# Will this change to a Trainium2 kernel pass its check?

The kernel runs 3 model parts in a row (beit, dsv2, gptneo) on the 8 cores of one Trainium2 chip. It is written with Tile and Bass and kept as a source tree under src/, which a build step joins into one file. The check builds it, runs it in the instruction-level simulator with the race detector on, and compares the outputs with a reference. The source before the change passes.

## The change

~~~diff
--- a/src/beit/finish.py
+++ b/src/beit/finish.py
@@ -32,11 +32,11 @@
         if p:
             latents.project(nc, arena, parts(t)[p - 1], d, s, p - 1)
             squares(nc, arena, c, t, s, p - 1)
-            warm(nc, arena, c, SUM[p - 1], 2)
+            warm(nc, arena, c, SUM[p - 1], 1)
+    squares(nc, arena, c, t, s, 3).then_inc(s.pe, 1)
     for last in latents.project(nc, arena, parts(t)[3], d, s, 3):
         last.then_inc(s.pe, 1)
-    squares(nc, arena, c, t, s, 3).then_inc(s.pe, 1)
-    nc.scalar.wait_ge(s.pe, 7)
+    nc.scalar.wait_ge(s.pe, 5)
     inv_root(nc, s, 0, t.rinv[:], arena.bank(6, 64), c.eps6[:], 1.0 / 1024)
     r = d.small[0:64, 0:1]
     inv_root(nc, s, 2, r, arena.bank(7, 1, rows=64), c.eps6[0:64, :], 1.0 / 1024)
--- a/src/beit/out_proj.py
+++ b/src/beit/out_proj.py
@@ -6,6 +6,7 @@
 from src.common.order import NUMBER
 from src.common.pe import accumulate, turn
 from src.common.sems import RING
+from src.common.warm import warm
 ALU = mybir.AluOpType
 ACT = mybir.ActivationFunctionType
 def spread(nc, arena, c, bank, row, stop=True):
@@ -54,6 +55,7 @@
     both, gap, var = arena.bank(2, 2), t.small[:, 0:1], t.small[:, 1:2]
     nc.tensor.wait_ge(s.dve, dve)
     nc.tensor.matmul(both, c.halves[:], t.aggr[:, 0, :], start=True, stop=True).then_inc(s.pe, 1)
+    warm(nc, arena, c, 6, 5)
     nc.vector.wait_ge(s.pe, pe + 1)
     nc.vector.tensor_tensor(gap, t.aggr[:, 0, 0:1], both[:, 0:1], ALU.subtract).then_inc(s.dve, 1)
     nc.vector.wait_ge(s.dve, dve + 1)
--- a/src/beit/stages.py
+++ b/src/beit/stages.py
@@ -69,7 +69,7 @@
             k.load(done, "beit.wup", "beit.wdn")
             warm(nc, arena, c, 6, 8)
             at = out_proj.project(nc, arena, c, t, s)
-            warm(nc, arena, c, 6, 8)
+            warm(nc, arena, c, 6, 12)
             at = out_proj.norm(nc, arena, c, t, s, at)
             done.update({(s.act, at[1] - 1): [t.hs0[:]], (s.dve, at[2] - 1): [t.hs1[:]], (s.act, at[1]): [t.hs2[:]], (s.dve, at[2]): [t.hs3[:]]})
             at = out_proj.turn_residual(nc, arena, c, t, s, at)
@@ -84,7 +84,7 @@
         with tc.tile_critical(name="beit_mlp", done=done):
             nc.sync.wait_ge(s.pe, 1)
             k.load(done, "dsv2.lift", "dsv2.wg0")
-            warm(nc, arena, c, 6, 6)
+            warm(nc, arena, c, 6, 1)
             at = mlp.up(nc, arena, c, t, s)
             done[(s.pe, at[0])] = [t.wup[:], *[x[:] for x in mlp.landing(t)]]
             at = mlp.down(nc, arena, t, s, at)
@@ -102,6 +102,8 @@
     done = {}
     with tc.tile_critical(name="beit_end", done=done):
         nc.scalar.preload_act_table_set("natural_log_exp_and_others")
+        nc.sync.wait_ge(s.pe, 1)
+        k.load(done, "dsv2.wg2", "dsv2.wu2")
         at = finish.run(nc, arena, c, t, k.d, s)
         done.update({(s.dve, 2 * p + 1): [y[:]] for p, y in enumerate(finish.parts(t))})
         done[(s.act, 2)] = [t.rinv[:]]
--- a/src/common/order.py
+++ b/src/common/order.py
@@ -3,8 +3,8 @@
     "dsv2.wqr", "beit.wo", "beit.bor", "beit.lsr", "dsv2.cos", "dsv2.sin", "dsv2.grow",
     "beit.wup", "beit.wdn",
     "dsv2.lift", "dsv2.wg0",
+    "dsv2.wg2", "dsv2.wu2",
     "gptneo.k0", "gptneo.k1", "dsv2.wo", "dsv2.wu0",
-    "dsv2.wg2", "dsv2.wu2",
     "dsv2.wg1", "dsv2.wu1", "dsv2.sg1", "dsv2.su1", "dsv2.wd0", "dsv2.wd1", "dsv2.wd2", "dsv2.wd3",
     "gptneo.wq", "gptneo.wk", "gptneo.wv", "gptneo.v0", "gptneo.v1", "gptneo.wo",
 )
--- a/src/dsv2/stages.py
+++ b/src/dsv2/stages.py
@@ -14,7 +14,8 @@
     with tc.collective(replica_groups=EVERY, shared_outs=[x[:] for x in (t.lat, t.mix0, t.mix1)], sems=3) as cc:
         done = {}
         with tc.tile_critical(name="dsv2_entry", done=done):
-            warm(nc, arena, c, 4, 6)
+            nc.sync.wait_ge(s.pe, 3)
+            k.load(done, "gptneo.k0", "dsv2.wu0")
             at = latents.norm(nc, arena, c, t, s)
             query.piece(nc, arena, t, 0)
             query.piece(nc, arena, t, 1)
@@ -25,13 +26,11 @@
             done[(s.dve, at[2])] = [arena.banks[3][:]]
             at = query.last_piece(nc, arena, t, s, at)
             settle(done, s, at, [t.wqc, t.latn, t.ktmp, t.krot, t.kcs, t.small, t.hT, t.rall, t.rq, t.qn, t.qr, t.qtab,
-                                 c.eye, c.ones, c.ones32, c.cols_b, c.eps6, *[arena.banks[i] for i in (1, 2, 4, 7)]])
+                                 c.eye, c.ones32, c.cols_b, c.eps6, *[arena.banks[i] for i in (1, 2, 4, 7)]])
         gather(cc, 2, beit.flat(t.lat), t.lsrc[:].rearrange("p k c -> p (k c)"))
         beit.rows(k)
         done = {}
         with tc.tile_critical(name="dsv2_mix", done=done):
-            nc.sync.wait_ge(s.pe, 1)
-            k.load(done, "gptneo.k0", "dsv2.wu0")
             at = lift.run(nc, arena, c, t, s, k.on_dve)
             at, first = mix.run(nc, arena, c, t, s, at)
             done[(s.act, first)] = [t.mixs0[:]]
@@ -46,8 +45,6 @@
     with tc.collective(replica_groups=EVERY, shared_outs=[x[:] for x in (t.xg0, t.xg1, t.ssall)], sems=4) as cc:
         done = {}
         with tc.tile_critical(name="dsv2_out", done=done):
-            nc.sync.wait_ge(s.pe, 1)
-            k.load(done, "dsv2.wg2", "dsv2.wu2")
             warm(nc, arena, c, 3, 8)
             at = out_proj.run(nc, arena, c, t, s)
             done.update({(s.dve, 1): [t.xgs0[:]], (s.dve, 2): [t.xgs1[:]], (s.dve, 5): [t.xgs2[:]], (s.dve, 7): [t.x2T[:]]})
--- a/src/dsv2/weights.py
+++ b/src/dsv2/weights.py
@@ -53,7 +53,7 @@
     out = arena.bank16(7)
     nc.tensor.wait_ge(s.dve, 1)
     turn(nc, out, (t.cs[:, i, :] for i in range(3)), c.eye).then_inc(s.pe, 1)
-    warm(nc, arena, c, 6, 8)
+    warm(nc, arena, c, 6, 10)
     nc.vector.wait_ge(s.pe, 1)
     nc.vector.tensor_copy(t.gates[:, 0, :], gates)
     nc.vector.tensor_copy(t.gates[0:64, 1, :], gates[0:64, :])
~~~

## Review

The diff reorders squares and project in src/beit/finish.py and lowers the scalar wait from 7 to 5. Which increments of s.pe does the finish stage make, and which of them does that wait count?

~~~text
$ cat -n src/beit/finish.py | sed -n '1,60p'
1	from concourse import mybir
2	from src.common.consts import first_column
3	from src.common.norms import inv_root
4	from src.common.pe import accumulate, empty
5	from src.common.warm import warm
6	from src.dsv2 import latents
7	ALU = mybir.AluOpType
8	SUM, ROWS = (1, 2, 4, 5), (6, 0, 5, 3)
9	def parts(t):
10	    return t.y0p0, t.y0p1, t.y0p2, t.y0p3
11	def piece(nc, arena, c, t, s, p):
12	    ls = first_column("beit_ls_m")
13	    y, part, ks = arena.bank(SUM[p], 128), (t.yall0, t.yall1, t.yall2, t.yall3)[p], slice(2 * p, 2 * p + 2)
14	    own = parts(t)[p]
15	    accumulate(nc, y, ((c.eye[:], part[:, r, :, :]) for r in range(8))).then_inc(s.pe, 1)
16	    nc.vector.wait_ge(s.pe, p + 1)
17	    for k in (2 * p, 2 * p + 1):
18	        last = nc.vector.scalar_tensor_tensor(own[:, k % 2, :], y[:, (k % 2) * 64:(k % 2 + 1) * 64], c.cols_a[:, ls + k:ls + k + 1],
19	                                              t.x1bT[:, k, :], ALU.mult, ALU.add)
20	    last.then_inc(s.dve, 1)
21	    nc.vector.wait_ge(s.dve, 2 * p + 1)
22	    nc.vector.tensor_tensor(t.sq[:, ks, :], own[:], own[:], ALU.mult).then_inc(s.dve, 1)
23	def squares(nc, arena, c, t, s, p):
24	    nc.tensor.wait_ge(s.dve, 2 * p + 2)
25	    for k in (2 * p, 2 * p + 1):
26	        row = nc.tensor.matmul(arena.bank(6, 64), c.ones[:], t.sq[:, k, :], start=k == 0, stop=k == 7)
27	        col = nc.tensor.matmul(arena.bank(7, 1, rows=64), t.sq[:, k, :], c.ones[:, 0:1], start=k == 0, stop=k == 7)
28	    return col
29	def run(nc, arena, c, t, d, s):
30	    for p in range(4):
31	        piece(nc, arena, c, t, s, p)
32	        if p:
33	            latents.project(nc, arena, parts(t)[p - 1], d, s, p - 1)
34	            squares(nc, arena, c, t, s, p - 1)
35	            warm(nc, arena, c, SUM[p - 1], 2)
36	    for last in latents.project(nc, arena, parts(t)[3], d, s, 3):
37	        last.then_inc(s.pe, 1)
38	    squares(nc, arena, c, t, s, 3).then_inc(s.pe, 1)
39	    nc.scalar.wait_ge(s.pe, 7)
40	    inv_root(nc, s, 0, t.rinv[:], arena.bank(6, 64), c.eps6[:], 1.0 / 1024)
41	    r = d.small[0:64, 0:1]
42	    inv_root(nc, s, 2, r, arena.bank(7, 1, rows=64), c.eps6[0:64, :], 1.0 / 1024)
43	    return 7, 4, 8, 0
44	def rows(nc, arena, c, t, pieces, s):
45	    for i, bank in enumerate(ROWS):
46	        tp = arena.bank16(bank)
47	        for k in range(8):
48	            for r in range(2):
49	                last = nc.tensor.transpose(tp[64 * r:64 * r + 64, k * 128:(k + 1) * 128], pieces[k // 2][:, 2 * i + r, k % 2, :], c.eye[:])
50	        last.then_inc(s.pe, 1)
51	        (nc.scalar if i == 1 else nc.vector).wait_ge(s.pe, i + 1)
52	        empty(nc, s, i == 1, row_tiles(t)[i][:], tp)
53	    return 4, 1, 3, 0
54	def row_tiles(t):
55	    return t.yrow0, t.yrow1, t.yrow2, t.yrow3
~~~

run increments s.pe four times in piece, once per item that latents.project returns, and once after squares; old wait 7 implies two items. From the call on line 33: which banks does latents.project write, and what does latents.norm, in the changed dsv2_entry, wait for?

~~~text
$ cat -n src/dsv2/latents.py | sed -n '1,70p'
1	from concourse import mybir
2	from src.common.consts import first_column
3	from src.common.norms import inv_root
4	ALU = mybir.AluOpType
5	ACT = mybir.ActivationFunctionType
6	def project(nc, arena, y0, t, s, p):
7	    nc.tensor.wait_ge(s.dve, 2 * p + 1)
8	    last = []
9	    for out, cols in ((arena.bank(0, rows=64), slice(0, 512)), (arena.bank(3, 64, rows=64), slice(512, 576))):
10	        for k in (2 * p, 2 * p + 1):
11	            mm = nc.tensor.matmul(out, y0[:, k % 2, :], t.wkv[:, k, cols], start=k == 0, stop=k == 7)
12	        last.append(mm)
13	    return last
14	def norm(nc, arena, c, t, s):
15	    lat, rot = arena.bank(0, rows=64), arena.bank(3, 64, rows=64)
16	    root, total, k512, scale = (t.small[0:64, i:i + 1] for i in range(4))
17	    nc.scalar.activation(k512, root, ACT.Square, scale=512.0 ** -0.5).then_inc(s.act, 1)
18	    nc.scalar.activation(t.latn[:], lat, ACT.Square, accum_out=total).then_inc(s.act, 1)
19	    nc.scalar.wait_ge(s.act, 2)
20	    inv_root(nc, s, 2, total, total, c.eps6[0:64, :], k512)
21	    nc.vector.scalar_tensor_tensor(t.ktmp[:, 0, :], rot, root, t.kcs[:, 0:64], ALU.mult, ALU.mult)
22	    nc.vector.scalar_tensor_tensor(t.ktmp[:, 1, 0:32], rot[:, 32:64], root, t.kcs[:, 64:96], ALU.mult, ALU.mult)
23	    nc.vector.scalar_tensor_tensor(t.ktmp[:, 1, 32:64], rot[:, 0:32], root, t.kcs[:, 96:128], ALU.mult, ALU.mult).then_inc(s.dve, 1)
24	    nc.vector.wait_ge(s.dve, 1)
25	    for d in range(2):
26	        add = nc.vector.tensor_tensor(t.krot[:, d, :], t.ktmp[:, 0, :], t.ktmp[:, 1, :], ALU.add)
27	    add.then_inc(s.dve, 1)
28	    nc.vector.wait_ge(s.act, 4)
29	    nc.vector.tensor_tensor(scale, root, total, ALU.mult).then_inc(s.dve, 1)
30	    nc.vector.wait_ge(s.dve, 3)
31	    nc.vector.tensor_scalar(t.latn[:], lat, scale, None, ALU.mult).then_inc(s.dve, 1)
32	    return 0, 4, 4, 0
33	def turn(nc, arena, c, t, s, at):
34	    pe, act, dve, pool = at
35	    g = first_column("dsv2_g_c")
36	    tp = arena.bank16(5)
37	    nc.tensor.wait_ge(s.dve, dve)
38	    for k in range(4):
39	        nc.tensor.transpose(tp[:, k * 64:(k + 1) * 64], t.latn[:, k * 128:(k + 1) * 128], c.eye[0:64, 0:64])
40	    nc.tensor.transpose(tp[:, 256:320], t.krot[:, :, :].rearrange("p d c -> p (d c)"), c.eye[0:64, 0:64]).then_inc(s.pe, 1)
41	    nc.vector.wait_ge(s.pe, pe + 1)
42	    nc.vector.tensor_tensor(t.lsrc[:, 0:4, :], tp[:, 0:256].rearrange("p (k t) -> p k t", k=4),
43	                            c.cols_b[:, g:g + 4].unsqueeze(2).broadcast_to([128, 4, 64]), ALU.mult)
44	    nc.vector.tensor_copy(t.lsrc[:, 4, :], tp[:, 256:320]).then_inc(s.dve, 1)
45	    return pe + 1, act, dve + 1, pool
~~~

How are the critical sections beit_out, beit_mlp and beit_end composed, and which tiles does the end section release at which counts?

~~~text
$ cat -n src/beit/stages.py | sed -n '50,125p'
50	        k.load(done, "beit.wo", "dsv2.grow", sp)
51	        warm(nc, arena, c, 5, 12)
52	        at = norm_in.run(nc, arena, c, t, s)
53	        done.update({(s.dve, at[2] - 1): [c.cols_a[:]], (s.dve, at[2]): [c.cols_b[:]]})
54	        at = qkv.run(nc, arena, c, t, s, at)
55	        at = mix.run(nc, arena, c, t, s, at)
56	        settle(done, s, at, [t.x, t.h, t.hT, t.stats, t.aggr, t.small, t.wq, t.wk, t.wv, t.qT, t.kT, t.v, t.p, t.pt, t.mixT, t.hank,
57	                             t.gb, c.eye, c.flip, c.ones, c.first, c.rows_a, c.rows_b, c.eps6, *arena.banks])
58	def feed_forward(k):
59	    nc, tc, arena, c, s, t = k.nc, k.tc, k.arena, k.c, k.s, k.b
60	    land = [t.mixr, *mlp.landing(t), t.yall0, t.yall1, t.yall2, t.yall3, k.d.hT, k.d.rall, k.d.wkv]
61	    with tc.collective(replica_groups=EVERY, shared_outs=[x[:] for x in land], sems=15) as cc:
62	        scatter(cc, 0, t.mixr[:], t.mixT[:], "R p (S c) -> S p R c")
63	        own_rows(k)
64	        vectors(k)
65	        dsv2.fold_query(k)
66	        done = {}
67	        with tc.tile_critical(name="beit_out", done=done):
68	            nc.sync.wait_ge(s.pe, 1)
69	            k.load(done, "beit.wup", "beit.wdn")
70	            warm(nc, arena, c, 6, 8)
71	            at = out_proj.project(nc, arena, c, t, s)
72	            warm(nc, arena, c, 6, 8)
73	            at = out_proj.norm(nc, arena, c, t, s, at)
74	            done.update({(s.act, at[1] - 1): [t.hs0[:]], (s.dve, at[2] - 1): [t.hs1[:]], (s.act, at[1]): [t.hs2[:]], (s.dve, at[2]): [t.hs3[:]]})
75	            at = out_proj.turn_residual(nc, arena, c, t, s, at)
76	            settle(done, s, at, [t.mixr, t.wo, t.lsa, t.bor, t.x1, t.stats, t.aggr, t.small, t.hn, t.x1bT, t.bls, c.eye, c.eye32, c.halves, c.ones,
77	                                 c.cols_a, c.eps6, *[arena.banks[i] for i in (0, 2, 3, 4, 5, 6, 7)]])
78	        for p, (dst, src) in enumerate(zip(mlp.landing(t), (t.hs0, t.hs1, t.hs2, t.hs3))):
79	            gather(cc, (1, 2, 13, 14)[p], flat(dst), src[:].rearrange("p k c -> p (k c)"), hold=p == 3)
80	        dsv2.tables(k)
81	        dsv2.fold_own(k)
82	        gather(cc, 12, k.d.wkv[:], k.d.wkvs[:])
83	        done = {}
84	        with tc.tile_critical(name="beit_mlp", done=done):
85	            nc.sync.wait_ge(s.pe, 1)
86	            k.load(done, "dsv2.lift", "dsv2.wg0")
87	            warm(nc, arena, c, 6, 6)
88	            at = mlp.up(nc, arena, c, t, s)
89	            done[(s.pe, at[0])] = [t.wup[:], *[x[:] for x in mlp.landing(t)]]
90	            at = mlp.down(nc, arena, t, s, at)
91	            for p, y in enumerate((t.ysrc0, t.ysrc1, t.ysrc2, t.ysrc3)):
92	                done.setdefault((s.act, at[1] - 6 + 2 * p), []).append(y[:])
93	            settle(done, s, at, [t.wdn, t.hid, c.cols_a, c.ones, c.eye, *arena.banks])
94	        for p in range(4):
95	            scatter(cc, 3 + p, flat((t.yall0, t.yall1, t.yall2, t.yall3)[p]), flat((t.ysrc0, t.ysrc1, t.ysrc2, t.ysrc3)[p]))
96	        last_sums(k)
97	        for p, (dst, src) in enumerate(zip(dsv2.landing(k), finish.parts(t))):
98	            gather(cc, 7 + p, flat(dst), src[:].rearrange("p k c -> p (k c)"))
99	        gather(cc, 11, k.d.rall[:], t.rinv[0:1, :])
100	def last_sums(k):
101	    nc, tc, arena, c, s, t = k.nc, k.tc, k.arena, k.c, k.s, k.b
102	    done = {}
103	    with tc.tile_critical(name="beit_end", done=done):
104	        nc.scalar.preload_act_table_set("natural_log_exp_and_others")
105	        at = finish.run(nc, arena, c, t, k.d, s)
106	        done.update({(s.dve, 2 * p + 1): [y[:]] for p, y in enumerate(finish.parts(t))})
107	        done[(s.act, 2)] = [t.rinv[:]]
108	        settle(done, s, at, [t.yall0, t.yall1, t.yall2, t.yall3, t.x1bT, t.sq, k.d.wkv, k.d.small,
109	                             c.eye, c.ones, c.cols_a, c.eps6, *arena.banks])
110	def rows(k):
111	    arena, t, s, done, pieces = k.arena, k.b, k.s, {}, dsv2.landing(k)
112	    with k.tc.tile_critical(name="beit_rows", done=done):
113	        at = finish.rows(k.nc, arena, k.c, t, pieces, s)
114	        settle(done, s, at, [k.d.hT, *finish.row_tiles(t), k.c.eye, *[arena.banks[i] for i in finish.ROWS]])
115	def output(k):
116	    for i, rows in enumerate(finish.row_tiles(k.b)):
117	        k.out(k.outs[0][i * 128:(i + 1) * 128, :], rows[:])
~~~

latents.project writes banks 0 and 3 and returns two matmuls, so pe 5 now follows squares and pe 7 the second projection; latents.norm first waits on s.act. The beit_out and beit_mlp sections gate loads on s.pe in lines 68-69 and 85-86; the diff adds such a gate to beit_end. The early loads of dsv2.wg2 and dsv2.wu2 follow from the diff: which order rules does src/common/order.py set?

~~~text
$ cat -n src/common/order.py | sed -n '1,40p'
1	ORDER = (
2	    "beit.x0", "beit.x1", "beit.x2", "beit.x3", "beit.wq", "beit.wk", "beit.wv", "beit.hank0", "beit.hank1",
3	    "dsv2.wqr", "beit.wo", "beit.bor", "beit.lsr", "dsv2.cos", "dsv2.sin", "dsv2.grow",
4	    "beit.wup", "beit.wdn",
5	    "dsv2.lift", "dsv2.wg0",
6	    "gptneo.k0", "gptneo.k1", "dsv2.wo", "dsv2.wu0",
7	    "dsv2.wg2", "dsv2.wu2",
8	    "dsv2.wg1", "dsv2.wu1", "dsv2.sg1", "dsv2.su1", "dsv2.wd0", "dsv2.wd1", "dsv2.wd2", "dsv2.wd3",
9	    "gptneo.wq", "gptneo.wk", "gptneo.wv", "gptneo.v0", "gptneo.v1", "gptneo.wo",
10	)
11	NUMBER = {name: n for n, name in enumerate(ORDER)}
~~~

Besides the order tuple, the hazards opened include memory under the early loads, load order on sync, gates on s.pe, and c.ones without release. Where are wg2, wu2, wu0 and k0 placed and loaded, and where are load and settle defined?

~~~text
$ grep -rnE 'wg2|wu2|wu0|wg0|\bk0\b|\.k0|def load|def settle|def warm|NUMBER|RING' src
src/gptneo/attention.py:2:from src.common.order import NUMBER
src/gptneo/attention.py:3:from src.common.sems import RING
src/gptneo/attention.py:28:    for load in (NUMBER["gptneo.v0"], NUMBER["gptneo.v1"]):
src/gptneo/attention.py:29:        nc.tensor.wait_ge(s.ring[load % RING], 16 * (load // RING + 1))
src/gptneo/weights.py:1:from src.common.order import NUMBER
src/gptneo/weights.py:3:from src.common.sems import RING
src/gptneo/weights.py:6:    load = NUMBER[f"gptneo.k{h}"]
src/gptneo/weights.py:7:    nc.tensor.wait_ge(s.ring[load % RING], 16 * (load // RING + 1))
src/gptneo/out_proj.py:3:from src.common.order import NUMBER
src/gptneo/out_proj.py:5:from src.common.sems import RING
src/gptneo/out_proj.py:11:    load = NUMBER["gptneo.wo"]
src/gptneo/out_proj.py:12:    nc.tensor.wait_ge(s.ring[load % RING], 16 * (load // RING + 1))
src/gptneo/loads.py:3:def loads(t, ins):
src/gptneo/qkv.py:2:from src.common.order import NUMBER
src/gptneo/qkv.py:4:from src.common.sems import RING
src/gptneo/qkv.py:9:    w, load = getattr(t, name), NUMBER["gptneo." + name]
src/gptneo/qkv.py:10:    nc.tensor.wait_ge(s.ring[load % RING], 16 * (load // RING + 1))
src/schedule.py:23:    def load(self, done, first, last, at=0):
src/common/warm.py:1:def warm(nc, arena, c, bank, n):
src/common/stream.py:1:from src.common.order import NUMBER, ORDER
src/common/stream.py:2:from src.common.sems import RING
src/common/stream.py:4:    numbers = range(NUMBER[first], NUMBER[last] + 1)
src/common/stream.py:7:        if n >= RING:
src/common/stream.py:8:            nc.sync.wait_ge(s.ring[n % RING], 16 * (n // RING))
src/common/stream.py:9:        nc.sync.dma_start(dst, src).then_inc(s.ring[n % RING], 16)
src/common/order.py:5:    "dsv2.lift", "dsv2.wg0",
src/common/order.py:6:    "gptneo.k0", "gptneo.k1", "dsv2.wo", "dsv2.wu0",
src/common/order.py:7:    "dsv2.wg2", "dsv2.wu2",
src/common/order.py:11:NUMBER = {name: n for n, name in enumerate(ORDER)}
src/common/consts.py:48:def load_columns(nc, c, s, ins):
src/common/consts.py:54:def load_first(nc, c, s, ins):
src/common/sems.py:1:RING = 24
src/common/sems.py:8:        self.ring = [tc.alloc_semaphore(f"ring{i}") for i in range(RING)]
src/common/sems.py:9:def settle(done, s, at, tensors):
src/beit/stages.py:86:            k.load(done, "dsv2.lift", "dsv2.wg0")
src/beit/norm_in.py:4:from src.common.order import NUMBER
src/beit/norm_in.py:5:from src.common.sems import RING
src/beit/norm_in.py:13:    load, var, rstd = NUMBER[f"beit.x{i}"], t.aggr[:, i, 1:2], t.small[:, i:i + 1]
src/beit/norm_in.py:14:    nc.vector.wait_ge(s.ring[load % RING], 16 * (load // RING + 1))
src/beit/norm_in.py:22:    load, total, minus, squares = NUMBER["beit.x3"], t.small[:, 4:5], t.small[:, 5:6], t.small[:, 6:7]
(90 lines in all)
~~~

src/common/stream.py lines 4-9 load contiguous numbers with a 24-slot ring on nc.sync, and order.py sets the numbers; placement was not shown. Looking from the dsv2 tiles to their plan: where do wkv, small and the other dsv2 tiles lie?

~~~text
$ cat -n src/dsv2/plan.py | sed -n '1,80p'
1	from src.common.arena import BF16, F32
2	TABLE = {
3	    "dsv2.wqr": ("raw", 0, [128, 16, 384], BF16),
4	    "dsv2.wkv": ("raw", 12288, [128, 8, 576], BF16),
5	    "dsv2.wkvo": ("raw", 21504, [128, 2, 576], BF16),
6	    "dsv2.wkvs": ("raw", 23808, [128, 576], BF16),
7	    "dsv2.wqc": ("attn", 0, [128, 8, 512], BF16),
8	    "dsv2.lift": ("attn", 17408, [128, 4, 512], BF16),
9	    "dsv2.wo": ("attn", 21504, [128, 16, 256], BF16),
10	    "dsv2.wg": ("gate", 0, [128, 16, 880], BF16),
11	    "dsv2.wu": ("up", 0, [128, 16, 880], BF16),
12	    "dsv2.wd": ("down", 0, [128, 7, 2048], BF16),
13	    "dsv2.half": ("act", 2048, [128, 3, 384], F32),
14	    "dsv2.halfo": ("act", 2048, [128, 576], F32),
15	    "dsv2.gown": ("const", 9984, [128, 2], F32),
16	    "dsv2.qtab": ("const", 3200, [128, 384], F32),
17	    "dsv2.cs": ("const", 4736, [128, 3, 128], BF16),
18	    "dsv2.kcs": ("const", 5504, [64, 128], BF16),
19	    "dsv2.cst": ("const", 7296, [128, 2, 96], BF16),
20	    "dsv2.tab": ("const", 7680, [128, 384], BF16),
21	    "dsv2.town": ("const", 8448, [128, 64], BF16),
22	    "dsv2.grow": ("const", 8960, [1, 384], BF16),
23	    "dsv2.gates": ("const", 5760, [128, 2, 384], BF16),
24	    "dsv2.lsrc": ("const", 7296, [128, 5, 64], BF16),
25	    "dsv2.latn": ("const", 7936, [64, 512], BF16),
26	    "dsv2.krot": ("const", 8960, [64, 2, 64], BF16),
27	    "dsv2.ktmp": ("const", 9216, [64, 2, 64], F32),
28	    "dsv2.small": ("const", 9728, [128, 64], F32),
29	    "dsv2.hT": ("attn", 8192, [128, 4, 8, 2, 64], BF16),
30	    "dsv2.rall": ("act", 0, [1, 8, 64], F32),
31	    "dsv2.rq": ("act", 2048, [128, 384], F32),
32	    "dsv2.lat": ("early", 8192, [128, 8, 5, 64], BF16),
33	    "dsv2.mix0": ("early", 13312, [128, 8, 384], BF16),
34	    "dsv2.mix1": ("early", 19456, [128, 8, 384], BF16),
35	    "dsv2.resid": ("early", 25600, [128, 6, 2, 64], BF16),
36	    "dsv2.qn": ("early", 27648, [128, 2, 384], BF16),
37	    "dsv2.qr": ("early", 29184, [128, 2, 384], BF16),
38	    "dsv2.kn": ("early", 30720, [128, 2, 384], BF16),
39	    "dsv2.v": ("early", 32256, [128, 3, 256], BF16),
40	    "dsv2.pt": ("early", 33792, [128, 2, 3, 384], BF16),
41	    "dsv2.p": ("early", 38400, [128, 3, 384], BF16),
42	    "dsv2.latv": ("act", 2048, [128, 4, 384], BF16),
43	    "dsv2.mixs0": ("act", 5120, [128, 384], BF16),
44	    "dsv2.mixs1": ("act", 5888, [128, 384], BF16),
45	    "dsv2.x2T": ("raw", 24576, [128, 2, 384], F32),
46	    "dsv2.residg": ("act", 6656, [128, 2, 384], BF16),
47	    "dsv2.xgs0": ("early", 35328, [128, 192], BF16),
48	    "dsv2.xgs1": ("early", 35712, [128, 192], BF16),
49	    "dsv2.xgs2": ("early", 36096, [128, 384], BF16),
50	    "dsv2.sq": ("early", 36864, [128, 2, 384], BF16),
51	    "dsv2.ssrow": ("early", 38400, [1, 384], F32),
52	    "dsv2.x2n": ("act", 5376, [128, 3, 256], F32),
53	    "dsv2.xg0": ("early", 0, [128, 8, 384], BF16),
54	    "dsv2.xg1": ("early", 6144, [128, 8, 384], BF16),
55	    "dsv2.ssall": ("early", 40960, [8, 384], F32),
56	    "dsv2.rst": ("early", 27648, [128, 384], F32),
57	    "dsv2.rstg": ("early", 29184, [128, 2, 384], F32),
58	    "dsv2.t1": ("early", 32256, [128, 2, 384], F32),
59	    "dsv2.t2": ("early", 35328, [128, 2, 384], F32),
60	    "dsv2.sil": ("early", 38400, [128, 2, 384], BF16),
61	    "dsv2.hid": ("act", 0, [128, 7, 384], BF16),
62	    "dsv2.ysrc0": ("early", 13312, [128, 2048], BF16),
63	    "dsv2.ysrc1": ("early", 17408, [128, 2048], BF16),
64	    "dsv2.ysrc2": ("early", 21504, [128, 2048], BF16),
65	    "dsv2.yall0": ("gate", 0, [128, 8, 256], BF16),
66	    "dsv2.yall1": ("gate", 4096, [128, 8, 256], BF16),
67	    "dsv2.y16all": ("gate", 12288, [128, 8, 256], BF16),
68	    "dsv2.y1all0": ("up", 0, [128, 8, 256], BF16),
69	    "dsv2.y1all1": ("up", 4096, [128, 8, 256], BF16),
70	    "dsv2.y1all2": ("up", 8192, [128, 8, 256], BF16),
71	    "dsv2.four": ("up", 12288, [128, 4, 256], F32),
72	    "dsv2.y16s": ("gate", 22016, [128, 16, 16], BF16),
73	    "dsv2.y1n0": ("gate", 25088, [128, 256], BF16),
74	    "dsv2.y1n1": ("gate", 25600, [128, 256], BF16),
75	    "dsv2.y1n2": ("gate", 26112, [128, 256], BF16),
76	}
~~~

Which offsets do yall0 to yall3, x1bT, sq, rinv and wdn hold, and what lives beside them?

~~~text
$ cat -n src/beit/plan.py | sed -n '1,60p'
1	from src.common.arena import BF16, F32
2	TABLE = {
3	    "beit.wq": ("early", 0, [128, 8, 128], BF16),
4	    "beit.wk": ("early", 2048, [128, 8, 128], BF16),
5	    "beit.wv": ("early", 4096, [128, 8, 128], BF16),
6	    "beit.wo": ("early", 6144, [128, 8, 1024], BF16),
7	    "beit.wup": ("early", 22528, [128, 8, 512], BF16),
8	    "beit.wdn": ("early", 30720, [128, 4, 1024], BF16),
9	    "beit.hank": ("early", 38912, [128, 2, 896], BF16),
10	    "beit.x": ("down", 0, [128, 4, 1024], BF16),
11	    "beit.h": ("down", 8192, [128, 4, 1024], BF16),
12	    "beit.hT": ("down", 16384, [128, 8, 512], BF16),
13	    "beit.qT": ("down", 24576, [128, 512], BF16),
14	    "beit.kT": ("down", 25600, [128, 512], BF16),
15	    "beit.v": ("down", 26624, [128, 4, 128], BF16),
16	    "beit.mixT": ("down", 27648, [128, 512], BF16),
17	    "beit.pt": ("down", 8192, [128, 2, 4, 512], BF16),
18	    "beit.p": ("act", 2048, [128, 3, 512], BF16),
19	    "beit.x1": ("down", 16384, [128, 512], F32),
20	    "beit.hn": ("down", 18432, [128, 512], BF16),
21	    "beit.lsa": ("up", 1024, [128, 512], BF16),
22	    "beit.bor": ("up", 2048, [1, 1024], BF16),
23	    "beit.lsr": ("up", 4096, [1, 1024], BF16),
24	    "beit.hs0": ("act", 8192, [128, 2, 64], BF16),
25	    "beit.hs1": ("act", 8448, [128, 2, 64], BF16),
26	    "beit.hs2": ("act", 8704, [128, 2, 64], BF16),
27	    "beit.hs3": ("act", 8960, [128, 2, 64], BF16),
28	    "beit.x1bT": ("act", 9216, [128, 8, 64], F32),
29	    "beit.hall0": ("up", 10240, [128, 8, 2, 64], BF16),
30	    "beit.hall1": ("up", 12288, [128, 8, 2, 64], BF16),
31	    "beit.hall2": ("up", 14336, [128, 8, 2, 64], BF16),
32	    "beit.hall3": ("up", 16384, [128, 8, 2, 64], BF16),
33	    "beit.yall0": ("up", 18432, [128, 8, 2, 64], BF16),
34	    "beit.yall1": ("up", 20480, [128, 8, 2, 64], BF16),
35	    "beit.yall2": ("up", 22528, [128, 8, 2, 64], BF16),
36	    "beit.yall3": ("up", 24576, [128, 8, 2, 64], BF16),
37	    "beit.mixr": ("up", 26624, [128, 8, 64], BF16),
38	    "beit.ysrc0": ("down", 8192, [128, 8, 2, 64], BF16),
39	    "beit.ysrc1": ("down", 10240, [128, 8, 2, 64], BF16),
40	    "beit.ysrc2": ("down", 12288, [128, 8, 2, 64], BF16),
41	    "beit.ysrc3": ("down", 14336, [128, 8, 2, 64], BF16),
42	    "beit.hid": ("down", 24576, [128, 4, 512], BF16),
43	    "beit.y0p0": ("act", 8192, [128, 2, 64], BF16),
44	    "beit.y0p1": ("act", 8448, [128, 2, 64], BF16),
45	    "beit.y0p2": ("act", 8704, [128, 2, 64], BF16),
46	    "beit.y0p3": ("act", 8960, [128, 2, 64], BF16),
47	    "beit.yrow0": ("act", 8448, [128, 1024], BF16),
48	    "beit.yrow1": ("act", 10496, [128, 1024], BF16),
49	    "beit.yrow2": ("raw", 27648, [128, 1024], BF16),
50	    "beit.yrow3": ("const", 7296, [128, 1024], BF16),
51	    "beit.sq": ("act", 6656, [128, 8, 64], BF16),
52	    "beit.rinv": ("act", 7680, [128, 64], F32),
53	    "beit.sel": ("act", 7168, [128, 4, 64], BF16),
54	    "beit.stats": ("act", 13312, [128, 4, 2, 6], F32),
55	    "beit.aggr": ("act", 13504, [128, 4, 2], F32),
56	    "beit.small": ("act", 13568, [128, 64], F32),
57	    "beit.gb": ("act", 13856, [128, 2, 8], F32),
58	    "beit.bls": ("act", 13824, [128, 8], F32),
59	}
~~~

The k.load calls of the diff lead to src/schedule.py line 23, where load is defined. What does load do, and in which order are the stages run?

~~~text
$ cat -n src/schedule.py | sed -n '1,70p'
1	from src.beit import stages as beit
2	from src.common import consts, stream
3	from src.common.arena import Arena, Names
4	from src.common.sems import Sems
5	from src.dsv2 import stages as dsv2
6	from src.dsv2 import loads as dsv2_loads
7	from src.dsv2 import plan as dsv2_plan
8	from src.beit import loads as beit_loads
9	from src.beit import plan as beit_plan
10	from src.gptneo import loads as gptneo_loads
11	from src.gptneo import plan as gptneo_plan
12	from src.gptneo import stages as gptneo
13	class Kernel:
14	    def __init__(self, tc, ins, outs):
15	        self.tc, self.nc, self.ins, self.outs = tc, tc.nc, ins, outs
16	        self.arena = Arena(tc.nc)
17	        self.c = Names(self.arena, consts.TABLE)
18	        self.s = Sems(tc)
19	        self.b = Names(self.arena, beit_plan.TABLE)
20	        self.d = Names(self.arena, dsv2_plan.TABLE)
21	        self.g = Names(self.arena, gptneo_plan.TABLE)
22	        self.loads = beit_loads.loads(self.b, ins) | dsv2_loads.loads(self.d, ins) | gptneo_loads.loads(self.g, ins)
23	    def load(self, done, first, last, at=0):
24	        return stream.issue(self.nc, self.s, self.loads, done, first, last, at)
25	    def out(self, dst, src):
26	        self.nc.sync.dma_start(dst, src)
27	def run(tc, ins, outs):
28	    k = Kernel(tc, ins, outs)
29	    beit.start(k)
30	    beit.attention(k)
31	    beit.feed_forward(k)
32	    dsv2.attention(k)
33	    dsv2.experts(k)
34	    with dsv2.sums(k) as cc:
35	        dsv2.last_tokens(k, cc)
36	        dsv2.rows(k, 0)
37	        dsv2.spread(k, cc, 0)
38	        beit.output(k)
39	        dsv2.rows(k, 1)
40	        dsv2.spread(k, cc, 1)
41	        gptneo.begin(k)
42	        credits = dsv2.sent(k, cc, 0)
43	        dsv2.spread(k, cc, 2, credits)
44	        gptneo.attend(k)
45	        dsv2.sent(k, cc, 1)
46	        gptneo.sent(k, cc)
47	        dsv2.last_sum(k, cc)
48	        gptneo.output(k)
~~~

Kernel.load passes straight to stream.issue; dsv2.wu fills area up from 0 with 16 rows of 880 BF16, 28160 bytes, and beit.yall0 to beit.yall3 lie in it at 18432 to 26624. Kernel.loads names dsv2_loads, which follows in src/dsv2: which rows of wg and wu do the pieces wg2 and wu2 fill?

~~~text
$ cat -n src/dsv2/loads.py | sed -n '1,40p'
1	import concourse.bass as bass
2	from src.dsv2.config import SPLIT
3	def tiles(ap):
4	    return ap.rearrange("(k p) n -> p k n", p=128)
5	def loads(t, ins):
6	    out = {"dsv2.wqr": (t.wqr[:], tiles(ins["dsv2_w_q"][:, :]), t.wqr),
7	           "dsv2.lift": (t.lift[:], tiles(ins["dsv2_w_lift"][:, :]), t.lift),
8	           "dsv2.wo": (t.wo[:], tiles(ins["dsv2_w_o"][:, :]), t.wo)}
9	    for w, name, a, b in ((t.wg, "g", "dsv2_w_gate", "dsv2_w_sg"), (t.wu, "u", "dsv2_w_up", "dsv2_w_su")):
10	        expert = tiles(ins[a][0, :, :])
11	        for part, cols in (("0", slice(0, SPLIT[0])), ("2", slice(*SPLIT)), ("1", slice(SPLIT[1], 704))):
12	            out[f"dsv2.w{name}{part}"] = (w[:, :, cols], expert[:, :, cols], w)
13	        out[f"dsv2.s{name}1"] = (w[:, :, 704:880], tiles(ins[b][:, :]), w)
14	    down, shared = ins["dsv2_w_down"], ins["dsv2_w_sd"]
15	    out["dsv2.wd0"] = (t.wd[:, 0:5, :], tiles(down[0, 0:640, :]), t.wd)
16	    out["dsv2.wd1"] = (t.wd[0:64, 5, :], down[0, 640:704, :], t.wd)
17	    out["dsv2.wd2"] = (t.wd[64:128, 5, :], shared[0:64, :], t.wd)
18	    out["dsv2.wd3"] = (t.wd[0:112, 6, :], shared[64:176, :], t.wd)
19	    for n, name in enumerate(("cos", "sin")):
20	        out["dsv2." + name] = (t.cst[:, n, :], ins["dsv2_" + name][:, :].rearrange("(p i) c -> p (i c)", i=3), t.cst)
21	    out["dsv2.grow"] = (t.grow[:], ins["dsv2_gates"][:, 0].unsqueeze(0), t.grow)
22	    return out
23	def own_tiles(t, ins, pid):
24	    for n in range(2):
25	        yield t.wkvo[:, n, :], ins["dsv2_w_kv"][bass.ds(pid * 128 + 1024 * n, 128), :]
~~~

The moved loads stand behind waits on s.pe, and stream.issue is given done; dsv2.wg and dsv2.wu are whole tiles in the plan. Read from the k.load calls of the diff: what does issue wait for before each transfer, and what does it place in done?

~~~text
$ cat -n src/common/stream.py | sed -n '1,30p'
1	from src.common.order import NUMBER, ORDER
2	from src.common.sems import RING
3	def issue(nc, s, loads, done, first, last, at=0):
4	    numbers = range(NUMBER[first], NUMBER[last] + 1)
5	    for i, n in enumerate(numbers):
6	        dst, src, tensor = loads[ORDER[n]]
7	        if n >= RING:
8	            nc.sync.wait_ge(s.ring[n % RING], 16 * (n // RING))
9	        nc.sync.dma_start(dst, src).then_inc(s.ring[n % RING], 16)
10	        nc.sync.nop().then_inc(s.sp, 1)
11	        done[(s.sp, at + i + 1)] = [tensor[:]]
12	    return at + len(numbers)
13	def own(nc, s, done, pairs, tensor, at):
14	    for dst, src in pairs:
15	        nc.sync.dma_start(dst, src).then_inc(s.own, 16)
16	    nc.sync.nop().then_inc(s.sp, 1)
17	    done[(s.sp, at + 1)] = [tensor[:]]
18	    return at + 1
~~~

src/dsv2/loads.py line 12 gives wu2 a column slice SPLIT of all 16 rows of 1760 bytes, so rows 10 to 15 can meet beit.yall0 to yall3 at 18432 to 26624. src/schedule.py names Arena. Does src/common/arena.py place these areas as plain addresses, and does anything reject overlap?

~~~text
$ cat -n src/common/arena.py | sed -n '1,70p'
1	from concourse import mybir
2	BF16, F32 = mybir.dt.bfloat16, mybir.dt.float32
3	P = 128
4	BASE, END = 16640, 229344
5	REGIONS = {
6	    "const": (0, 10752),
7	    "gate": (10752, 28160),
8	    "up": (38912, 28160),
9	    "down": (67072, 28672),
10	    "attn": (95744, 29696),
11	    "raw": (125440, 30720),
12	    "early": (156160, 42496),
13	    "act": (198656, 13984),
14	}
15	assert all(a + n <= END - BASE for a, n in REGIONS.values())
16	class Arena:
17	    def __init__(self, nc):
18	        self.nc = nc
19	        slab = nc.alloc_sbuf_tensor("arena", [P, END - BASE - 64], mybir.dt.uint8)
20	        assert slab is not None
21	        self.banks = [nc.alloc_psum_tensor(f"bank{i}", [P, 512], F32) for i in range(8)]
22	    def place(self, name, region, at, shape, dtype=BF16):
23	        first, room = REGIONS[region]
24	        size = (2 if dtype == BF16 else 4)
25	        for n in shape[1:]:
26	            size *= n
27	        assert at % 32 == 0 and at + size <= room, f"{name}: {at} + {size} bytes in {region} of {room}"
28	        return self.nc.alloc_sbuf_tensor_at(name, list(shape), dtype, offset=BASE + first + at)
29	    def bank(self, i, cols=512, rows=P):
30	        return self.banks[i][0:rows, 0:cols]
31	    def bank16(self, i):
32	        return self.banks[i][:, :].bitcast(BF16)
33	class Names:
34	    def __init__(self, arena, table):
35	        for name, (region, at, shape, dtype) in table.items():
36	            setattr(self, name.split(".")[1], arena.place(name, region, at, shape, dtype))
~~~

src/common/arena.py line 28 places tiles at fixed offsets, and its assert on line 27 checks region size and alignment; those lines reject no overlap. wu2 meets the yall tiles if its column slice is not empty. What is SPLIT, which loads.py line 11 uses, and where do the gptneo k tiles lie, loaded earlier in the diff?

~~~text
$ grep -rnE '^SPLIT|"gptneo\.k[a-z0-9]*"' src
src/gptneo/plan.py:3:    "gptneo.kp": ("raw", 0, [128, 2, 16, 128], BF16),
src/gptneo/plan.py:29:    "gptneo.kn": ("up", 27552, [128, 32], F32),
src/common/order.py:6:    "gptneo.k0", "gptneo.k1", "dsv2.wo", "dsv2.wu0",
src/dsv2/stages.py:34:            k.load(done, "gptneo.k0", "dsv2.wu0")
src/dsv2/config.py:3:SPLIT = 256, 384
~~~

The last result gave SPLIT as 256, 384 and gptneo.kp at raw 0. Each wu2 row slice spans bytes 512 to 768 of its 1760-byte row, so rows 11 to 14 fall into yall0 to yall3. Open, because the deciding lines were not read: how Tile treats this overlap, the s.pe gate of 3 in dsv2_entry, and whether that section still uses c.ones. Does the check report the overlap, and as what?

## Verdict

1. The change moves loads wg2 and wu2 into beit_end behind s.pe 1, moves gptneo.k0 to dsv2.wu0 into dsv2_entry behind s.pe 3, reorders finish.run and alters warm counts.
2. Order: order.py and the new calls agree; stream.py lines 4-9 derive ring slots and waits from the numbers.
3. finish.run: pieces give pe 1 to 4, squares 5, projections 6 and 7. Wait 5 covers banks 6 and 7, which inv_root reads; latents.project writes banks 0 and 3. The returned count 7 still includes the projections.
4. Memory: dsv2.wu starts at up 0 with rows of 1760 bytes. SPLIT is 256, 384, so wu2 writes bytes 512 to 768 of every row. Row 11 gives 19872-20128 in yall0 (18432-20480), row 12 gives 21632-21888 in yall1, row 13 gives 23392-23648 in yall2, row 14 gives 25152-25408 in yall3.
5. Before, wg2 and wu2 were loaded in dsv2_out, a section after beit_end had settled the yall tiles. Now nc.sync waits for pe 1, which is piece 0 alone. finish.py line 15 reads yall1 to yall3 on nc.tensor for pe 2 to 4, and stream.py adds no wait for those reads. The write of wu2 is unordered with them.
6. Open: the gate pe 3 in dsv2_entry, remaining uses of c.ones there, and Tile's treatment of the overlap. The unordered write to yall1 to yall3 weighs most: likely a data race.

Forecast: data race.

## The check

~~~text
tile_stack_beit_dsv2_gptneo.py: 47 modules, 1798 lines
E   concourse.bass_interp.WorkerRaceCondition: Worker process crashed during simulation: 1 (exit code 1), 2 (exit code 1), 3 (exit code 1), 4 (exit code 1), 5 (exit code 1), 6 (exit code 1), 7 (exit code 1), 8 (exit code 1)
E   Worker 1 raised bass_rust.RaceCondition: Single-core race (core 0)
E   WRITE(timed_kernel/dsv2.wu_172) without proper synchronization with prior op READ(timed_kernel/beit.yall1_139) which is PE instruction #344, but this WRITE is only synchronized with PE instructions through #339. The current op is SDMA packets on HWDGE queue of SP (qSPDynamicHW) engines 0,1,2,3,4,5,6,7,8,9,10,11,12,13,14,15 (#37 on engine 0).
E   Prior Instruction I-1168 :  PE Matmult out=[dt.float32@bank2_set:[[512, 128], [1, 128]]] in=[dt.bfloat16@timed_kernel/beit.yall1_139_set+512:[[1024, 128], [1, 128]], dt.bfloat16@timed_kernel/const.eye_94_set:[[128, 128], [1, 128]]] start_tensor_calc=False stop_tensor_calc=False tile_size=(128, 128) tile_position=(0, 0)  layer=timed_kernel
E   Current Instruction I-1149 :  SP DMACopy wait:S[Pool_88]>=13 out=[dt.bfloat16@timed_kernel/dsv2.wu_172_set+256:[[14080, 128], [880, 16], [1, 128]]] in=[dt.bfloat16@dsv2_w_up_set+256:[[704, 128], [90112, 16], [1, 128]]] queue=qSPDynamicHW mode=Copy oob_is_err=True cce_op=AluOpType.bypass single_packet=False ant_dge_precooked=True  update:S[ring21]+=16 layer=timed_kernel
E   Prior READ AP: PhysicalAccessPattern(ap=[[1024, 128], [1, 128]], offset=512, dtype=dt.bfloat16, dynamic_ap_info=None, memref='timed_kernel/beit.yall1_139', memsetref='timed_kernel/beit.yall1_139_set', shape_register=None, bass_ap=None)
E   Current WRITE AP: PhysicalAccessPattern(ap=[[14080, 128], [880, 16], [1, 128]], offset=256, dtype=dt.bfloat16, dynamic_ap_info=None, memref='timed_kernel/dsv2.wu_172', memsetref='timed_kernel/dsv2.wu_172_set', shape_register=None, bass_ap=None)
E   Shadow view of prior READ:705
E   Shadow view of current WRITE:796
E   Prior Instruction Traceback:
E     File "test_sim_stack_beit_dsv2_gptneo.py", line 1161, in test_tile_stack_beit_dsv2_gptneo
E       _rtest()
E     File "test_sim_stack_beit_dsv2_gptneo.py", line 867, in test_tile_stack_beit_dsv2_gptneo
E       _ret = tile_stack_beit_dsv2_gptneo_kernel(tc, ins, outs)
E     File "src/main.py:6, in tile_stack_beit_dsv2_gptneo_kernel
E       schedule__run(tc, ins, outs)
E     File "src/schedule.py:31, in schedule__run
E       beit_stages__feed_forward(k)
E     File "src/beit/stages.py:96, in beit_stages__feed_forward
E       beit_stages__last_sums(k)
E     File "src/beit/stages.py:107, in beit_stages__last_sums
E       at = beit_finish__run(nc, arena, c, t, k.d, s)
E     File "src/beit/finish.py:31, in beit_finish__run
E       beit_finish__piece(nc, arena, c, t, s, p)
E     File "src/beit/finish.py:15, in beit_finish__piece
E       common_pe__accumulate(nc, y, ((c.eye[:], part[:, r, :, :]) for r in range(8))).then_inc(s.pe, 1)
E     File "src/common/pe.py:4, in common_pe__accumulate
E       mm = nc.tensor.matmul(out, w, x, start=i == 0, stop=i == len(terms) - 1)
E   Current Instruction Traceback:
E     File "test_sim_stack_beit_dsv2_gptneo.py", line 1161, in test_tile_stack_beit_dsv2_gptneo
E       _rtest()
E     File "test_sim_stack_beit_dsv2_gptneo.py", line 867, in test_tile_stack_beit_dsv2_gptneo
E       _ret = tile_stack_beit_dsv2_gptneo_kernel(tc, ins, outs)
E     File "src/main.py:6, in tile_stack_beit_dsv2_gptneo_kernel
E       schedule__run(tc, ins, outs)
E     File "src/schedule.py:31, in schedule__run
E       beit_stages__feed_forward(k)
E     File "src/beit/stages.py:96, in beit_stages__feed_forward
E       beit_stages__last_sums(k)
E     File "src/beit/stages.py:106, in beit_stages__last_sums
...
E     File "src/common/stream.py:9, in common_stream__issue
E       nc.sync.dma_start(dst, src).then_inc(s.ring[n % common_sems__RING], 16)
E   caused by RuntimeError: in instruction I-1149: OpDebugInfo(OpDebugInfoData { op_name: None, tensorizer_id: None, filename: Some("tile_stack_beit_dsv2_gptneo.py"), lineno: Some(688), bass_funcname: Some("common_stream__issue"), kernel_name: Some("test_tile_stack_beit_dsv2_gptneo:timed_kernel"), 
E   (The other workers' errors are in this exception's `raised`, and on stderr.)
1 failed
~~~

## Finding the cause

The check answers data race: SP DMACopy into dsv2.wu is ordered with PE only through #339, and PE #344 reads yall1. Ordering the load after piece 3 may cure that. The two open points of dsv2_entry come next: who still reads c.ones, and which increments of s.pe lead to the gate of 3?

~~~text
$ grep -rnE 'c\.ones\b|then_inc\(s\.pe' src/dsv2
src/dsv2/stages.py:51:            settle(done, s, at, [t.wo, t.mix0, t.mix1, t.resid, t.residg, t.sq, t.ssrow, c.ones, c.eye, c.cols_b,
src/dsv2/stages.py:67:        settle(done, s, at, [t.xg0, t.xg1, t.wg, t.wu, t.ssall, t.rst, t.rstg, t.gates, t.t1, t.t2, t.sil, t.hid, c.ones, c.eye, c.ones32,
src/dsv2/down.py:16:    mm.then_inc(s.pe, 1)
src/dsv2/experts.py:19:    nc.tensor.matmul(ss, c.ones32[0:8, :], t.ssall[:], start=True, stop=True).then_inc(s.pe, 1)
src/dsv2/experts.py:35:        half(nc, arena, t, s, t.wg, "g", b, j, 1).then_inc(s.pe, 1)
src/dsv2/experts.py:39:        half(nc, arena, t, s, t.wu, "u", 2 + b, j, 1).then_inc(s.pe, 1)
src/dsv2/query.py:16:    nc.tensor.matmul(row, c.ones32[0:1, :], t.rall[0:1, 2:8, :], start=True, stop=True).then_inc(s.pe, 1)
src/dsv2/query.py:25:        piece(nc, arena, t, 3, (n,)).then_inc(s.pe, 1)
src/dsv2/latents.py:40:    nc.tensor.transpose(tp[:, 256:320], t.krot[:, :, :].rearrange("p d c -> p (d c)"), c.eye[0:64, 0:64]).then_inc(s.pe, 1)
src/dsv2/start.py:17:        settle(done, s, at, [t.cs, t.cst, t.kcs, t.tab, t.town, t.grow, t.gates, t.qtab, k.c.eye, k.c.ones,
src/dsv2/lift.py:13:        accumulate(nc, out, ((t.lift[:, k, h * 256:h * 256 + 128], t.lat[:, 2:8, k, :]) for k in range(4))).then_inc(s.pe, 1)
src/dsv2/lift.py:22:        accumulate(nc, out, ((t.latv[:, k, j * 128:(j + 1) * 128], v[:, k, :, :]) for k in range(4))).then_inc(s.pe, 1)
src/dsv2/finish.py:6:    turn(nc, arena.bank(5), blocks[0:4], c.eye32).then_inc(s.pe, 1)
src/dsv2/finish.py:7:    turn(nc, arena.bank(6), blocks[4:6], c.eye32).then_inc(s.pe, 1)
src/dsv2/attention.py:20:        nc.tensor.matmul(out, t.qr[:, h, q], t.lat[:, 2:4 + 2 * i, 4, :], start=False, stop=True).then_inc(s.pe, 1)
src/dsv2/attention.py:26:        mm.then_inc(s.pe, 1)
src/dsv2/weights.py:46:    nc.tensor.matmul(gates, c.ones[0:1, :], t.grow[:], start=True, stop=True).then_inc(s.pe, 1)
src/dsv2/weights.py:55:    turn(nc, out, (t.cs[:, i, :] for i in range(3)), c.eye).then_inc(s.pe, 1)
src/dsv2/weights.py:66:    nc.tensor.transpose(own, t.town[:], c.eye[:]).then_inc(s.pe, 1)
src/dsv2/out_proj.py:36:        contract(1, 0, tokens).then_inc(s.pe, 1)
src/dsv2/out_proj.py:39:    contract(1, 1, every).then_inc(s.pe, 1)
src/dsv2/out_proj.py:47:        nc.tensor.matmul(ss, c.ones[:], t.sq[:, m, :], start=m == 0, stop=m == 1).then_inc(s.pe, 1)
~~~

The diff also drops warm from dsv2_entry and removes c.ones from settle. Read from the hunk of src/dsv2/stages.py: which calls remain in dsv2_entry, and what does the section pass to settle for the memory that gptneo.k0 to dsv2.wu0 overwrite?

~~~text
$ cat -n src/dsv2/stages.py | sed -n '1,60p'
1	from contextlib import contextmanager
2	from src.beit import stages as beit
3	from src.beit.finish import row_tiles as beit_rows
4	from src.common.counts import Counts, finish
5	from src.common.exchange import EVERY, credit, gather, hold, scatter
6	from src.common.sems import settle
7	from src.common.warm import warm
8	from src.dsv2 import attention as mix
9	from src.dsv2.config import HALVES
10	from src.dsv2 import down as out_sums, experts as hidden, finish as total, latents, lift, out_proj, query
11	from src.gptneo import stages as gptneo
12	def attention(k):
13	    nc, tc, arena, c, s, t = k.nc, k.tc, k.arena, k.c, k.s, k.d
14	    with tc.collective(replica_groups=EVERY, shared_outs=[x[:] for x in (t.lat, t.mix0, t.mix1)], sems=3) as cc:
15	        done = {}
16	        with tc.tile_critical(name="dsv2_entry", done=done):
17	            nc.sync.wait_ge(s.pe, 3)
18	            k.load(done, "gptneo.k0", "dsv2.wu0")
19	            at = latents.norm(nc, arena, c, t, s)
20	            query.piece(nc, arena, t, 0)
21	            query.piece(nc, arena, t, 1)
22	            at = latents.turn(nc, arena, c, t, s, at)
23	            done[(s.dve, at[2])] = [t.lsrc[:], arena.banks[0][:], arena.banks[5][:]]
24	            query.piece(nc, arena, t, 2)
25	            at = query.roots(nc, arena, c, t, s, at)
26	            done[(s.dve, at[2])] = [arena.banks[3][:]]
27	            at = query.last_piece(nc, arena, t, s, at)
28	            settle(done, s, at, [t.wqc, t.latn, t.ktmp, t.krot, t.kcs, t.small, t.hT, t.rall, t.rq, t.qn, t.qr, t.qtab,
29	                                 c.eye, c.ones32, c.cols_b, c.eps6, *[arena.banks[i] for i in (1, 2, 4, 7)]])
30	        gather(cc, 2, beit.flat(t.lat), t.lsrc[:].rearrange("p k c -> p (k c)"))
31	        beit.rows(k)
32	        done = {}
33	        with tc.tile_critical(name="dsv2_mix", done=done):
34	            at = lift.run(nc, arena, c, t, s, k.on_dve)
35	            at, first = mix.run(nc, arena, c, t, s, at)
36	            done[(s.act, first)] = [t.mixs0[:]]
37	            settle(done, s, at, [t.lat, t.latv, t.lift, t.kn, t.v, t.qn, t.qr, t.p, t.pt, t.small, t.mixs1, t.hT, t.resid, t.residg,
38	                                 c.eye, c.mask, c.cols_b, *arena.banks])
39	        for h, (dst, src) in enumerate(((t.mix0, t.mixs0), (t.mix1, t.mixs1))):
40	            gather(cc, h, dst[:], src[:])
41	        for h in range(2):
42	            gptneo.keys(k, h)
43	def experts(k):
44	    nc, tc, arena, c, s, t = k.nc, k.tc, k.arena, k.c, k.s, k.d
45	    with tc.collective(replica_groups=EVERY, shared_outs=[x[:] for x in (t.xg0, t.xg1, t.ssall)], sems=4) as cc:
46	        done = {}
47	        with tc.tile_critical(name="dsv2_out", done=done):
48	            warm(nc, arena, c, 3, 8)
49	            at = out_proj.run(nc, arena, c, t, s)
50	            done.update({(s.dve, 1): [t.xgs0[:]], (s.dve, 2): [t.xgs1[:]], (s.dve, 5): [t.xgs2[:]], (s.dve, 7): [t.x2T[:]]})
51	            settle(done, s, at, [t.wo, t.mix0, t.mix1, t.resid, t.residg, t.sq, t.ssrow, c.ones, c.eye, c.cols_b,
52	                                 *[arena.banks[i] for i in (0, 1, 2, 3, 4)]])
53	        for i, tokens in enumerate(HALVES):
54	            gather(cc, i, t.xg0[:, :, tokens], (t.xgs0, t.xgs1)[i][:])
55	        gather(cc, 2, t.xg1[:], t.xgs2[:])
56	        gather(cc, 3, t.ssall[:], t.ssrow[:], "R p c -> S (R p) c")
57	    done = {}
58	    with tc.tile_critical(name="dsv2_x2rows", done=done):
59	        at = total.residual_rows(nc, arena, c, t, s)
60	        settle(done, s, at, [t.x2T, t.x2n, c.eye32, arena.banks[5], arena.banks[6]])
~~~

The calls query.piece and query.last_piece stand in the same critical section as the gate at s.pe 3. What does each read, which memory do those reads cover, and where do their increments of s.pe fall?

~~~text
$ cat -n src/dsv2/query.py | sed -n '1,60p'
1	from concourse import mybir
2	from src.dsv2 import config
3	ALU = mybir.AluOpType
4	BANKS = (4, 1, 2, 7)
5	def piece(nc, arena, t, p, outputs=range(4)):
6	    h = t.hT[:, p, :, :, :]
7	    for n in outputs:
8	        for k in range(2):
9	            mm = nc.tensor.matmul(arena.bank(BANKS[n], 384), t.wqc[:, 2 * p + k, n * 128:(n + 1) * 128], h[:, 2:8, k, :],
10	                                  start=p == 0 and k == 0, stop=p == 3 and k == 1)
11	    return mm
12	def roots(nc, arena, c, t, s, at):
13	    pe, act, dve, pool = at
14	    row = arena.bank(3, 384)
15	    nc.tensor.wait_ge(s.dve, dve)
16	    nc.tensor.matmul(row, c.ones32[0:1, :], t.rall[0:1, 2:8, :], start=True, stop=True).then_inc(s.pe, 1)
17	    nc.vector.wait_ge(s.pe, pe + 1)
18	    nc.vector.tensor_scalar(t.rq[:], row, config.SCALE, None, ALU.mult)
19	    nc.vector.tensor_tensor(t.qtab[:], row, t.qtab[:], ALU.mult).then_inc(s.dve, 1)
20	    return pe + 1, act, dve + 1, pool
21	def last_piece(nc, arena, t, s, at):
22	    pe, act, dve, pool = at
23	    nc.vector.wait_ge(s.dve, dve)
24	    for n in range(4):
25	        piece(nc, arena, t, 3, (n,)).then_inc(s.pe, 1)
26	        nc.vector.wait_ge(s.pe, pe + n + 1)
27	        dst, table = ((t.qr, t.qtab) if n % 2 else (t.qn, t.rq))
28	        nc.vector.tensor_tensor(dst[:, n // 2, :], arena.bank(BANKS[n], 384), table[:], ALU.mult).then_inc(s.dve, 1)
29	    return pe + 4, act, dve + 4, pool
~~~

gptneo.kp lies at raw 0 and fills 8192 bytes. The other side of the overlap check for the earlier load is the gptneo plan, which the grep for SPLIT named. In which areas do the gptneo tiles lie?

~~~text
$ cat -n src/gptneo/plan.py | sed -n '1,35p'
1	from src.common.arena import BF16, F32
2	TABLE = {
3	    "gptneo.kp": ("raw", 0, [128, 2, 16, 128], BF16),
4	    "gptneo.vp": ("raw", 8192, [128, 2, 16, 128], BF16),
5	    "gptneo.wq": ("raw", 16384, [128, 16, 256], BF16),
6	    "gptneo.wk": ("attn", 0, [128, 16, 256], BF16),
7	    "gptneo.wv": ("attn", 8192, [128, 16, 256], BF16),
8	    "gptneo.wo": ("attn", 16384, [128, 2, 2048], BF16),
9	    "gptneo.oall": ("gate", 16384, [128, 8, 256], BF16),
10	    "gptneo.xT": ("up", 20480, [128, 16, 16], BF16),
11	    "gptneo.cen": ("up", 20992, [128, 16, 16], F32),
12	    "gptneo.sq": ("up", 22016, [128, 16, 16], BF16),
13	    "gptneo.hg": ("up", 23040, [128, 16, 17], BF16),
14	    "gptneo.rst": ("up", 23584, [128, 16], F32),
15	    "gptneo.qf": ("up", 23808, [128, 32], F32),
16	    "gptneo.qb": ("up", 23936, [128, 32], BF16),
17	    "gptneo.vn": ("up", 24000, [128, 32], F32),
18	    "gptneo.prod": ("up", 24128, [128, 32], F32),
19	    "gptneo.sT": ("up", 24256, [128, 32], F32),
20	    "gptneo.pT": ("up", 24384, [128, 32], BF16),
21	    "gptneo.mix": ("up", 24448, [128, 32], BF16),
22	    "gptneo.small": ("up", 24512, [32, 16], F32),
23	    "gptneo.diag": ("up", 24576, [32, 32], F32),
24	    "gptneo.p": ("up", 24704, [32, 128], BF16),
25	    "gptneo.os": ("up", 24960, [128, 16, 16], BF16),
26	    "gptneo.xb": ("up", 25472, [128, 16, 16], F32),
27	    "gptneo.o": ("up", 26496, [128, 2, 128], BF16),
28	    "gptneo.pe": ("up", 27008, [32, 129], F32),
29	    "gptneo.kn": ("up", 27552, [128, 32], F32),
30	}
~~~

In src/dsv2 the grep shows no c.ones use in latents.py or query.py. In dsv2_entry the gate of 3 is met by latents.turn, query.roots and the first increment of last_piece. Does gating wg2 and wu2 on the fourth piece clear the check?

The message names the SP DMACopy that writes dsv2.wu and updates ring21 (load wu2) against PE #344, the read of beit.yall1 at src/beit/finish.py line 15; the write is ordered with PE only through #339. The change put nc.sync.wait_ge(s.pe, 1) and the loads wg2 and wu2 at lines 105-106 of src/beit/stages.py. Piece 0 raises s.pe to 1; pieces 1, 2 and 3 raise it to 2, 3 and 4 after their reads of yall1, yall2 and yall3. Columns 256 to 384 of rows 11 to 14 of dsv2.wu lie in yall0 to yall3 (up 18432 to 26624), so the DMA may overwrite unread sums. Before the change wu2 was loaded in dsv2_out, after the beit_end section.

~~~diff
--- a/src/beit/stages.py
+++ b/src/beit/stages.py
@@ -102,7 +102,7 @@
     done = {}
     with tc.tile_critical(name="beit_end", done=done):
         nc.scalar.preload_act_table_set("natural_log_exp_and_others")
-        nc.sync.wait_ge(s.pe, 1)
+        nc.sync.wait_ge(s.pe, 4)
         k.load(done, "dsv2.wg2", "dsv2.wu2")
         at = finish.run(nc, arena, c, t, k.d, s)
         done.update({(s.dve, 2 * p + 1): [y[:]] for p, y in enumerate(finish.parts(t))})
~~~

The check likely passes. At s.pe 4 the matmuls of all four pieces have read yall0 to yall3, and squares and the last projection follow without touching area up. The loads still start inside beit_end, ahead of their old place in dsv2_out.

~~~text
tile_stack_beit_dsv2_gptneo.py: 47 modules, 1798 lines
Relative error of output 0 in the simulator: 3.510e-03
Relative error of output 1 in the simulator: 5.922e-03
Relative error of output 2 in the simulator: 6.524e-03
1 passed
~~~

## Why

The change loads dsv2.wu2 in beit_end on nc.sync after wait_ge(s.pe, 1) in src/beit/stages.py. That count follows piece 0 alone, while the matmuls of src/beit/finish.py line 15 read yall1, yall2 and yall3 before counts 2, 3 and 4. With SPLIT at 256, 384, the wu2 columns of rows 11 to 14 of dsv2.wu lie in yall0 to yall3 in area up. The check raised RaceCondition: the SP DMACopy into dsv2.wu, updating ring21, against the PE read of yall1. With only the wait raised to 4 and the rest of the change kept, the check passed, which bears this out.

In these runs, loading wu2 over the yall tiles failed when gated on the first piece's count, and held when it came after the reads of all four pieces.

Read before the verdict: src/beit/finish.py:1-60, src/dsv2/latents.py:1-70, src/beit/stages.py:50-125, src/common/order.py:1-40, src/dsv2/plan.py:1-80, src/beit/plan.py:1-60, src/schedule.py:1-70, src/dsv2/loads.py:1-40, src/common/stream.py:1-30, src/common/arena.py:1-70.
